# Will this change to a Trainium2 kernel pass its check?

The kernel runs 3 model parts in a row (gemma, jetmoe, whisper) on the 8 cores of one Trainium2 chip. It is written with Tile and Bass and kept as a source tree under src/, which a build step joins into one file. The check builds it, runs it in the instruction-level simulator with the race detector on, and compares the outputs with a reference. The source before the change passes.

## The change

~~~diff
--- a/src/common/sync.py
+++ b/src/common/sync.py
@@ -50,4 +50,7 @@
         if queue:
             instruction.then_inc(queue[0], 1)
         self.owed = queue[1:]
+    def settle(self, issue):
+        while self.owed:
+            self(issue())
 
--- a/src/jetmoe/body.py
+++ b/src/jetmoe/body.py
@@ -5,15 +5,15 @@
 from src.common.sync import section, shift_code
 from src.jetmoe.combine import finish_sums, hand_on, send_rows, start_sums
 from src.jetmoe.config import (
-    AHEAD, BATCHES, COMPLETE, DOWN, E, HALVES, HIDDEN, LAST, N_GROUPS, N_PIECES, SEND_BEHIND, SENDS, SHARED_AT, TB,
+    AHEAD, BATCHES, COMPLETE, DOWN, E, HALVES, HIDDEN, LAST, N_GROUPS, N_PIECES, SEND_BEHIND, SENDS, SHARED_AT, SUMS_AT, TB,
 )
 from src.jetmoe.dispatch import (
     evacuate_gathered, evacuate_half, evacuate_tile, gather_tile, norm_scales, slot_scales_prepare, sum_squares,
     transpose_tile,
 )
-from src.jetmoe.down import copy_rows, cut_windows, down_pieces, turn_windows
+from src.jetmoe.down import add_nothing, copy_rows, cut_windows, down_pieces, turn_windows
 from src.jetmoe.overflow import recompute_dense
-from src.jetmoe.plan import DOWN_BANKS, LATE
+from src.jetmoe.plan import CUT_BANKS, DOWN_BANKS, LAST_BANKS, LATE, TURN_BANKS
 from src.jetmoe.route import load_slots_in_use, load_window_starts
 from src.jetmoe.routed import activate_gate, gate_projection, multiply_up, up_projection
 from src.jetmoe.shared import (
@@ -34,7 +34,7 @@
         "transpose:1 gather:1 half:1:0:act half:1:1:dve squares:1 preload:silu",
         "products:0",
         """norms:0:2 products:1 activate:0 activate:1 resume squares:2 transpose:2 gather:2 take:2 norms:2:3 turn:0
-        products:2 turn:1 activate:2""",
+        products:2 activate:2 turn:1""",
     )
     play(k, order[step], STAGES)
     if step == TB - 1:
@@ -80,28 +80,41 @@
         done(p.sent, TB, k.s_send, k.hs_all, k.wsd, *(shared_down_bank(k, b) for b in range(2)))
         summing = [k.bank[b] for b, (first, _) in enumerate(DOWN_BANKS) if first < DOWN[0][3]]
         done(p.summed, TB, k.hid, *summing, *k.ring.read())
-def down_section(k, p):
-    with section(k.tc, "down") as done:
-        for i, groups in enumerate(BATCHES):
-            done(p.rows[groups[-1]], 2, k.y_send[i])
-        done(p.rows[N_GROUPS - 1], 2, k.yw, k.c.ident, k.hid, *k.bank)
-        last = [i for i in k.ring.last_pieces() if i >= 2 * N_PIECES + SHARED_AT]
-        for n, i in enumerate(last):
-            done(p.spent, n + 1, k.ring.slots[i % k.ring.n])
-        p.down.spent = p.spent
-        down_pieces(k, p, range(SHARED_AT, COMPLETE[0] + 2))
+def take_pieces(k, p, done, first, end):
+    last = [n for n in range(first, end) if not k.ring.has_later(2 * N_PIECES + n)]
+    for count, n in enumerate(last):
+        done(p.spent, count + 1, k.ring.slots[(2 * N_PIECES + n) % k.ring.n])
+    down_pieces(k, p, range(first, end))
+    p.settle(lambda: add_nothing(k))
+    return p.spent, len(last)
+def cut_and_copy(k, p, groups):
+    for which in (DVE, ACT):
+        for g in groups:
+            cut_windows(k, p, g, which)
+        for g in groups:
+            copy_rows(k, p, g, which)
+def rows_section(k, p):
+    with section(k.tc, "rows") as done:
+        take_pieces(k, p, done, SHARED_AT, COMPLETE[0] + 2)
         turn_windows(k, p, 0)
         turn_windows(k, p, 1)
-        down_pieces(k, p, range(COMPLETE[0] + 2, len(DOWN)))
-        turn_windows(k, p, 2)
-        turn_windows(k, p, 3)
-        for which in (DVE, ACT):
-            for groups in ((0, 1), (2, 3)):
-                for g in groups:
-                    cut_windows(k, p, g, which)
-                for g in groups:
-                    copy_rows(k, p, g, which)
+        cut_and_copy(k, p, [g for i in AHEAD for g in BATCHES[i]])
+        for i in AHEAD:
+            done(p.rows[BATCHES[i][-1]], 2, k.y_send[i])
+        done(p.rows[BATCHES[AHEAD[-1]][-1]], 2, k.yw, k.c.ident, k.hid, *k.bank)
         k.nc.gpsimd.wait_ge(k.ring.freed, SEND_BEHIND)
+def pieces_section(k, p, first, end):
+    with section(k.tc, f"pieces{first}") as done:
+        reached = take_pieces(k, p, done, first, end)
+        done(*reached, k.hid, *(k.bank[b] for b in LAST_BANKS))
+def last_section(k, p):
+    with section(k.tc, "last") as done:
+        take_pieces(k, p, done, SUMS_AT, len(DOWN))
+        for g in BATCHES[LAST]:
+            turn_windows(k, p, g)
+        cut_and_copy(k, p, BATCHES[LAST])
+        used = {b for g in BATCHES[LAST] for b in (*CUT_BANKS[g].values(), *TURN_BANKS[g])}
+        done(p.rows[N_GROUPS - 1], 2, k.yw, k.c.ident, k.hid, k.y_send[LAST], *(k.bank[b] for b in sorted(used)))
 def routed_expert(k):
     p = k.p
     gate_up_section(k, p)
@@ -121,19 +134,25 @@
     with k.tc.If(flag > 0):
         recompute_dense(k)
 def down_and_sums(k, between):
+    p = k.p
     shared_rows_exchange(k)
     k.ex_hidden.settle()
-    down_section(k, k.p)
-    k.free(*(f"slot{i}" for i in range(k.ring.n)))
-    k.finished_tiles()
+    p.down.spent = p.spent
+    rows_section(k, p)
+    k.own_tiles()
     k.rows = {i: send_rows(k, i) for i in AHEAD}
-    k.ex_root = open_exchange(k, k.finished, len(BATCHES), 0, "c")
     for i in AHEAD:
         for g in BATCHES[i]:
             start_sums(k, g)
+    pieces_section(k, p, COMPLETE[0] + 2, SUMS_AT)
+    for i in AHEAD:
         finish_batch(k, i)
         hand_on(k, i)
     k.handed = k.copied
+    last_section(k, p)
+    k.free(*(f"slot{i}" for i in range(k.ring.n)))
+    k.finished_tiles()
+    k.ex_root = open_exchange(k, k.finished, len(BATCHES), 0, "c")
     between()
     for g in BATCHES[LAST]:
         start_sums(k, g)
--- a/src/jetmoe/config.py
+++ b/src/jetmoe/config.py
@@ -29,6 +29,7 @@
 IN_SBUF = (2, 4, 6)
 DOWN = [(r, 2, 0, 10) for r in range(0, 22, 2)] + [(r, min(5, 22 - r), 10, 6) for r in range(0, 22, 5)]
 COMPLETE = (10, 10, 15, 15)
+SUMS_AT = 14
 SEND_BEHIND = 2 * N_PIECES + COMPLETE[0] + 1
 FSJ = FSL // 16
 HALVES = ((0, 6), (6, FSJ))
--- a/src/jetmoe/down.py
+++ b/src/jetmoe/down.py
@@ -3,7 +3,7 @@
 from src.common.products import take
 from src.common.ring import Sums
 from src.jetmoe.config import CAP, COMPLETE, DOWN, GROUPS, NF, N_GROUPS, PER_BANK, STRIDE, WIN, in_batch
-from src.jetmoe.plan import CUT_BANKS, DOWN_BANKS, TURN_BANKS
+from src.jetmoe.plan import CUT_BANKS, DOWN_BANKS, LAST_BANKS, TURN_BANKS
 from src.jetmoe.routed import slots_matmul
 def down_sums(k):
     return Sums(k.bank, DOWN_BANKS, CAP, STRIDE)
@@ -27,6 +27,9 @@
             w, start, last = piece[:, ts(a * cols + c, P)], fb == 0 and sums.opens(blk), fb == NF - 1
             mm = slots_matmul(k, sums[blk], w, k.hid[:, fb, :], fb == 0, start=start, stop=last)
             p.down.took(n, mm, *([ends[blk]] if last and blk in ends else ()))
+def add_nothing(k):
+    place = k.bank[LAST_BANKS[0]][:, PER_BANK * STRIDE : PER_BANK * STRIDE + 1]
+    return k.nc.tensor.matmul(place, k.c.zeros[:, 0:P], k.c.zero_columns(1), start=False, stop=False, skip_group_check=True)
 def cut_windows(k, p, g, which):
     if which not in CUT_BANKS[g]:
         return
--- a/src/jetmoe/layer.py
+++ b/src/jetmoe/layer.py
@@ -40,10 +40,11 @@
         self.hs_last = tile("last", "hs_last", [P, TURNS, 2, 16])
         self.sg_last = tile("last", "sg_last", [P, FSL], F32)
         self.s_send = tile("s_send", "s_send", [P, TB, DSL])
-    def finished_tiles(self):
+    def own_tiles(self):
         self.own = [
             self.tile("own_last" if i == LAST else "own", f"own{i}", [OWN, batch_width(i)]) for i in range(len(BATCHES))
         ]
+    def finished_tiles(self):
         self.near, self.far = [], []
         for i, in_sbuf in enumerate(IN_SBUF):
             n, rows = batch_width(i), T - in_sbuf * OWN
--- a/src/jetmoe/plan.py
+++ b/src/jetmoe/plan.py
@@ -46,6 +46,7 @@
 CUT_BANKS = ({DVE: 0, ACT: 1}, {DVE: 2, ACT: 3}, {DVE: 4}, {ACT: 5})
 TURN_BANKS = ((6, 7), (0, 1), (2, 3), (4, 5))
 SUM_BANKS = ({DVE: 2, ACT: 3}, {DVE: 6, ACT: 7}, {ACT: 0}, {ACT: 1})
+LAST_BANKS = (4, 5)
 LATE_BANKS = (0, 1)
 LATE, KEPT = ("own", "small", "y_recv_last", "y_send_last"), ("near", "next", "own_last")
 
--- a/src/schedule.py
+++ b/src/schedule.py
@@ -44,14 +44,14 @@
     jetmoe_body.routed_expert(moe)
     text = Whisper(program, program.outs[2], moe.following[0:TEXT_TOKENS, :])
     with program.tc.manual_schedule():
-        jetmoe_body.down_and_sums(moe, lambda: whisper_body.first_stages(text))
+        jetmoe_body.down_and_sums(moe, lambda: (whisper_body.first_stages(text), store_rows(gemma)))
         gemma.map.close()
         moe.map.let_go(*(bank for bank in range(N_BANKS) if bank not in LATE_BANKS))
         moe.free(*(region for region in moe.map.regions if region not in (*LATE, *KEPT)))
         whisper_body.token_path(
             text, moe.handed, lambda: jetmoe_body.finish_last(moe),
             [lambda: collect(moe, AHEAD), lambda: collect(moe, (LAST,))],
-            [lambda: (store_rows(gemma), store_moe(moe, AHEAD)), lambda: store_moe(moe, (LAST,))],
+            [lambda: store_moe(moe, AHEAD), lambda: store_moe(moe, (LAST,))],
         )
 def feed(moe, slots, pieces=None, **how):
     moe.slots(*slots)
~~~

## Review

Nothing has been read yet beyond the change itself, which splits the down section into three sections and interleaves the sums. This look opens src/jetmoe/body.py to ask how the old order ran and where each section stands.

~~~text
$ cat -n src/jetmoe/body.py | sed -n '1,80p'
1	from src.common.exchange import open_exchange
2	from src.common.hw import ACT, AF, DVE, N_BANKS, N_CORES, P, POOL
3	from src.common.order import play
4	from src.common.ring import Reader
5	from src.common.sync import section, shift_code
6	from src.jetmoe.combine import finish_sums, hand_on, send_rows, start_sums
7	from src.jetmoe.config import (
8	    AHEAD, BATCHES, COMPLETE, DOWN, E, HALVES, HIDDEN, LAST, N_GROUPS, N_PIECES, SEND_BEHIND, SENDS, SHARED_AT, TB,
9	)
10	from src.jetmoe.dispatch import (
11	    evacuate_gathered, evacuate_half, evacuate_tile, gather_tile, norm_scales, slot_scales_prepare, sum_squares,
12	    transpose_tile,
13	)
14	from src.jetmoe.down import copy_rows, cut_windows, down_pieces, turn_windows
15	from src.jetmoe.overflow import recompute_dense
16	from src.jetmoe.plan import DOWN_BANKS, LATE
17	from src.jetmoe.route import load_slots_in_use, load_window_starts
18	from src.jetmoe.routed import activate_gate, gate_projection, multiply_up, up_projection
19	from src.jetmoe.shared import (
20	    shared_activate, shared_down_bank, shared_down_products, shared_gather_send, shared_products, shared_rows_exchange,
21	    shared_turn, take_shared_rows,
22	)
23	LEAP = {DVE: 0, ACT: 140, POOL: 190}
24	def preload(k, function):
25	    k.nc.scalar.preload_act_table(dict(silu=AF.Silu)[function])
26	STAGES = dict(
27	    preload=preload, resume=lambda k: k.resume(), squares=sum_squares, transpose=transpose_tile, gather=gather_tile, take=evacuate_tile, half=evacuate_half,
28	    norms=norm_scales, prepare_scales=slot_scales_prepare, gathered=evacuate_gathered,
29	    products=shared_products, activate=shared_activate, turn=shared_turn, load_slots=load_slots_in_use,
30	)
31	def early_tiles(k, step):
32	    order = (
33	        "squares:0 transpose:0 gather:0 take:0",
34	        "transpose:1 gather:1 half:1:0:act half:1:1:dve squares:1 preload:silu",
35	        "products:0",
36	        """norms:0:2 products:1 activate:0 activate:1 resume squares:2 transpose:2 gather:2 take:2 norms:2:3 turn:0
37	        products:2 turn:1 activate:2""",
38	    )
39	    play(k, order[step], STAGES)
40	    if step == TB - 1:
41	        k.hidden = shared_gather_send(k, 0)
42	def last_tile(k):
43	    order = """
44	        squares:3 transpose:3 gather:3 half:3:0:dve norms:3:4 half:3:1:dve turn:2 products:3 gathered prepare_scales
45	    """
46	    play(k, order, STAGES)
47	    k.hidden += shared_gather_send(k, 1)
48	def connect_hidden(k):
49	    k.hidden_tiles()
50	    landings = [tile for _, _, landing in k.beside for tile in landing]
51	    sends = len(HALVES) * len(HIDDEN) + len(k.beside)
52	    k.ex_hidden = open_exchange(k, [k.hs_all, *landings], sends, 1, "b", patient=False)
53	def connect(k, following):
54	    k.received_tiles(following)
55	    remote = [k.s_recv, *k.y_recv, k.following]
56	    k.ex = open_exchange(k, remote, SENDS, 1, "a", patient=False)
57	def shared_expert(k):
58	    play(k, "load_slots", STAGES)
59	def gate_up_section(k, p):
60	    nc = k.nc
61	    with section(k.tc, "gate_up") as done:
62	        k.shape_reg = nc.tensor.shape_register(0)
63	        nc.tensor.move_shape([k.shape_reg], [[(1, k.n_slots)]])
64	        shared_activate(k, TB - 1, p)
65	        gate_projection(k, p)
66	        activate_gate(k, p)
67	        up_projection(k, p)
68	        multiply_up(k, p)
69	        used = [k.hsT[-1], k.hs_last, k.sg_last, k.rstd, k.c.ident, k.rs_wide, k.pick, k.slot_rstd]
70	        done(p.tile3, 4, *used, k.hid, *k.bank, *k.ring.read())
71	        done(p.upped, N_BANKS, k.sg, k.hT)
72	def down_start_section(k, p):
73	    with section(k.tc, "down_start") as done:
74	        p.down = Reader(k.ring, k.nc.tensor, p, 2 * N_PIECES, len(DOWN), P)
75	        down_pieces(k, p, range(SHARED_AT))
76	        k.nc.tensor.wait_ge(p.upped, N_BANKS)
77	        for b in range(TB):
78	            shared_down_products(k, p, b)
79	        take_shared_rows(k, p)
80	        done(p.sent, TB, k.s_send, k.hs_all, k.wsd, *(shared_down_bank(k, b) for b in range(2)))
~~~

The first lines of body.py show the early-tile order and the first sections. This look opens src/common/sync.py to ask what section, done, owed and the counters behind the new settle method do.

~~~text
$ cat -n src/common/sync.py | sed -n '1,80p'
1	from contextlib import contextmanager
2	from concourse import mybir
3	from src.common.hw import SP, engine
4	class Semaphores:
5	    def __init__(self, tc):
6	        self.tc, self.held = tc, {}
7	    def get(self, name):
8	        if name not in self.held:
9	            self.held[name] = self.tc.alloc_semaphore(name)
10	        return self.held[name]
11	    def ring(self, name, n):
12	        return [self.get(f"{name}{i}") for i in range(n)]
13	    def engines(self, *names):
14	        return [self.get(f"by_{name}") for name in names]
15	@contextmanager
16	def section(tc, name, after=None):
17	    listed = {}
18	    def done(sem, value, *tiles):
19	        listed.setdefault((sem, value), []).extend(tile[:] for tile in tiles)
20	    with tc.tile_critical(name=name, done=listed) as inner:
21	        if after is not None:
22	            start_after(tc, inner, after)
23	        yield done
24	def start_after(tc, instruction, earlier, reason="(no reason given)"):
25	    info = mybir.DependencyInfo(mybir.DependencyClass.Sync, mybir.DependencyReason.DATA)
26	    tc.add_manual_dep(instruction, earlier.ins.name, info, reason=reason)
27	def no_wait(tc, later, earlier, reason):
28	    tc.declare_no_dep(later.ins, earlier.ins, reason=reason)
29	def shift_code(nc, nops):
30	    for which, (n, tile) in nops.items():
31	        waiter = engine(nc, which)
32	        for _ in range(n):
33	            waiter.keepalive_nop([waiter.lower_ap(tile[:])])
34	def look_back(nc, *spent, on=SP):
35	    waiter = engine(nc, on)
36	    waiter.keepalive_nop([waiter.lower_ap(tile[:]) for tile in spent])
37	def in_turn(completed, jobs, first=0):
38	    for n, (on, issue, sem) in enumerate(jobs):
39	        on.wait_ge(completed, first + n + 1)
40	        issue().then_inc(sem, 1)
41	class Signals:
42	    def __init__(self, sems, *names, **rings):
43	        self.owed = []
44	        for name in names:
45	            setattr(self, name, sems.get(name))
46	        for name, n in rings.items():
47	            setattr(self, name, sems.ring(name, n))
48	    def __call__(self, instruction, *sems):
49	        queue = [*self.owed, *sems]
50	        if queue:
51	            instruction.then_inc(queue[0], 1)
52	        self.owed = queue[1:]
~~~

The first lines of body.py show that the Reader is made at line 74 of body.py with k.ring, p and len(DOWN). This look opens src/common/ring.py to ask what has_later, last_pieces, freed and took do.

~~~text
$ cat -n src/common/ring.py | sed -n '1,80p'
1	from math import prod
2	from typing import NamedTuple
3	from src.common.hw import ts
4	from src.common.sync import section
5	class Piece(NamedTuple):
6	    src: object
7	    shape: tuple
8	class Ring:
9	    def __init__(self, program, n, pieces):
10	        self.tc, self.nc, sems = program.tc, program.nc, program.sems
11	        self.fed, self.freed, self.issued = sems.ring("fed", n), sems.get("freed"), sems.get("issued")
12	        self.n, self.pieces, self.slots = n, list(pieces), {}
13	        self.parts = [1] * len(self.pieces)
14	        self.used = {}
15	    def feed(self, name, numbers, after=None, parts=1):
16	        sync = self.nc.sync
17	        with section(self.tc, name, after) as done:
18	            done(self.issued, 1, *(self.slots[slot] for slot in sorted({i % self.n for i in numbers})))
19	            sync.sem_inc(self.issued, 1)
20	            for i in numbers:
21	                if i >= self.n:
22	                    sync.wait_ge(self.freed, i - self.n + 1)
23	                src, shape = self.pieces[i]
24	                dst, self.parts[i], width = self._place(i, shape), parts, shape[-1] // parts
25	                for n in range(parts):
26	                    at = (slice(None),) * len(shape) + (ts(n, width),)
27	                    sync.dma_start(out=dst[at], in_=src[at]).then_inc(self.fed[i % self.n], 16)
28	    def _place(self, i, shape):
29	        dst = self.slots[i % self.n][:, 0 : prod(shape)]
30	        return dst.rearrange("p (a d) -> p a d", a=shape[0]) if len(shape) == 2 else dst
31	    def wait(self, engine, i):
32	        engine.wait_ge(self.fed[i % self.n], 16 * sum(self.parts[i % self.n : i + 1 : self.n]))
33	    def piece(self, i):
34	        self.used[i % self.n] = self.slots[i % self.n]
35	        return self.slots[i % self.n]
36	    def read(self):
37	        used, self.used = list(self.used.values()), {}
38	        return used
39	    def has_later(self, i):
40	        return i + self.n < len(self.pieces)
41	    def last_pieces(self):
42	        return [i for i in range(len(self.pieces)) if not self.has_later(i)]
43	class Sums:
44	    def __init__(self, banks, spans, width, stride):
45	        self.banks, self.spans, self.width, self.stride = banks, spans, width, stride
46	    def find(self, n):
47	        return next((b, n - first) for b, (first, count) in enumerate(self.spans) if first <= n < first + count)
48	    def opens(self, n):
49	        return self.find(n)[1] == 0
50	    def completes(self, n):
51	        b, place = self.find(n)
52	        return place == self.spans[b][1] - 1
53	    def __getitem__(self, n):
54	        b, place = self.find(n)
55	        return self.banks[b][:, place * self.stride : place * self.stride + self.width]
56	    def all_of(self, b):
57	        columns = self.banks[b][:, 0 : self.spans[b][1] * self.stride]
58	        return columns.rearrange("p (a s) -> p a s", s=self.stride)[:, :, 0 : self.width]
59	def spans(count, per_bank):
60	    return [(first, min(per_bank, count - first)) for first in range(0, count, per_bank)]
61	class Reader:
62	    def __init__(self, ring, engine, signal, first, pieces, block, spent=None):
63	        self.ring, self.engine, self.signal, self.first, self.spent = ring, engine, signal, first, spent
64	        self.left = [prod(ring.pieces[first + n].shape) // block for n in range(pieces)]
65	        self.waited = 0
66	    def piece(self, n):
67	        while self.waited <= n:
68	            self.ring.wait(self.engine, self.first + self.waited)
69	            self.waited += 1
70	        return self.ring.piece(self.first + n)
71	    def took(self, n, instruction, *sems):
72	        self.left[n] -= 1
73	        if self.left[n] == 0:
74	            sems = [*sems, self.ring.freed]
75	            if self.spent is not None and not self.ring.has_later(self.first + n):
76	                sems.append(self.spent)
77	        self.signal(instruction, *sems)
~~~

The first lines of body.py import the down pieces, windows and row copies from src/jetmoe/down.py. This look asks which banks, semaphores and engines those functions use, on which the new order of the sections depends.

~~~text
$ cat -n src/jetmoe/down.py | sed -n '1,80p'
1	import concourse.bass as bass
2	from src.common.hw import ACT, BF16, DVE, N_CORES, P, engine, ts
3	from src.common.products import take
4	from src.common.ring import Sums
5	from src.jetmoe.config import CAP, COMPLETE, DOWN, GROUPS, NF, N_GROUPS, PER_BANK, STRIDE, WIN, in_batch
6	from src.jetmoe.plan import CUT_BANKS, DOWN_BANKS, TURN_BANKS
7	from src.jetmoe.routed import slots_matmul
8	def down_sums(k):
9	    return Sums(k.bank, DOWN_BANKS, CAP, STRIDE)
10	def down_order(n):
11	    _, rows, col, cols = DOWN[n]
12	    groups = [GROUPS[g] for g in range(N_GROUPS) if COMPLETE[g] == n]
13	    spans = [range(first - col, first - col + count) for first, count in groups] or [range(cols)]
14	    return [(a, c) for span in spans for a in range(rows) for c in span]
15	def down_pieces(k, p, pieces):
16	    seen, sums = 0, down_sums(k)
17	    for n in pieces:
18	        row, _, col, cols = DOWN[n]
19	        piece = p.down.piece(n)
20	        ends = {sum(GROUPS[g]) - 1: p.full[g] for g in range(N_GROUPS) if COMPLETE[g] == n}
21	        for a, c in down_order(n):
22	            fb, blk = row + a, col + c
23	            need = max(sums.find(blk)[0], fb // PER_BANK) + 1
24	            if n <= COMPLETE[0] and need > seen:
25	                k.nc.tensor.wait_ge(p.upped, need)
26	                seen = need
27	            w, start, last = piece[:, ts(a * cols + c, P)], fb == 0 and sums.opens(blk), fb == NF - 1
28	            mm = slots_matmul(k, sums[blk], w, k.hid[:, fb, :], fb == 0, start=start, stop=last)
29	            p.down.took(n, mm, *([ends[blk]] if last and blk in ends else ()))
30	def cut_windows(k, p, g, which):
31	    if which not in CUT_BANKS[g]:
32	        return
33	    b, sums = CUT_BANKS[g][which], down_sums(k)
34	    at, n = DOWN_BANKS[b]
35	    engine(k.nc, which).wait_ge(p.full[g], 1)
36	    for c in range(N_CORES):
37	        src = sums.all_of(b)[:, :, bass.ds(k.start_of[c], WIN)].rearrange("p a (u r) -> p a u r", u=2)
38	        last = take(k.nc, which, k.yw[:, at : at + n, :, c, :], src)
39	    last.then_inc(p.cut[g], 1)
40	def turn_windows(k, p, g):
41	    nc = k.nc
42	    first, n = GROUPS[g]
43	    nc.tensor.wait_ge(p.cut[g], len(CUT_BANKS[g]))
44	    if g and TURN_BANKS[g] == TURN_BANKS[g - 1]:
45	        nc.tensor.wait_ge(p.rows[g - 1], 2)
46	    for u, b in enumerate(TURN_BANKS[g]):
47	        tb = k.bank[b][:].bitcast(BF16)
48	        for a in range(n):
49	            mm = nc.tensor.transpose(tb[:, ts(a, P)], k.yw[:, first + a, u].rearrange("p s r -> p (s r)"), k.c.ident[:])
50	            p(mm, *[p.turned[g]] * (a == n - 1))
51	def copy_rows(k, p, g, which):
52	    _, n = GROUPS[g]
53	    u = (DVE, ACT).index(which)
54	    engine(k.nc, which).wait_ge(p.turned[g], u + 1)
55	    i, at = in_batch(g)
56	    src, dst = k.bank[TURN_BANKS[g][u]][:].bitcast(BF16)[:, 0 : n * P], k.y_send[i][:, u, at : at + n * P]
57	    take(k.nc, which, dst, src).then_inc(p.rows[g], 1)
~~~

The first lines of body.py import DOWN_BANKS from src/jetmoe/plan.py, where the change adds LAST_BANKS. This look asks which bank each down block, cut, turn and sum takes.

~~~text
$ cat -n src/jetmoe/plan.py | sed -n '1,80p'
1	from src.common.arena import SLOT, area
2	from src.common.hw import ACT, DVE
3	REGIONS = dict(
4	    gates=area("A", 4416, 160),
5	    small=area("H1", 0, 2 * SLOT),
6	    ws=area("D2", 4608, 11264),
7	    hT=area("D0 D1", 20992, 5376),
8	    last=area("C", 2 * SLOT, 1088),
9	    more=area("H2", 4096, 640),
10	    xT=area("D0 D1", 26368, 8192),
11	    hsT=area("F", 13824, 4608),
12	    hsT_last=area("D0 D1", 34560, 1536),
13	    s_send=area("D2", 2 * SLOT, 2048),
14	    hs_all=area("F", 0, 11264),
15	    next=area("F", 11264, 2560),
16	    s_recv=area("H2", 0, 4096),
17	    y_recv=area("A B", 0, 5120),
18	    y_recv_last=area("A B", 5120, 3072),
19	    near=area("E", 0, 8704),
20	    own=area("H2", 19520, 2560),
21	    own_last=area("H2", 22720, 1536),
22	    sg=area("H2", 4736, 14784),
23	    hid=area("D0 D1", 26368, 7392),
24	    yw=area("D2", SLOT, SLOT),
25	    y_send=area("F G", 13920, 5120),
26	    y_send_last=area("F G", 24576, 3072),
27	    slot0=area("H1", 2 * SLOT, SLOT),
28	    slot1=area("C", 0, SLOT),
29	    slot2=area("C", SLOT, SLOT),
30	    slot3=area("D0", 0, SLOT),
31	    slot4=area("D3", 0, SLOT),
32	    slot5=area("D3", SLOT, SLOT),
33	    slot6=area("H0", 0, SLOT),
34	    slot7=area("H0", SLOT, SLOT),
35	    slot8=area("H0", 2 * SLOT, SLOT),
36	    slot9=area("D2", 0, SLOT),
37	    slot10=area("D2", SLOT, SLOT),
38	    slot11=area("E", 0, SLOT),
39	    slot12=area("D0", SLOT, SLOT),
40	    slot13=area("G", 0, SLOT),
41	    dense=area("C"),
42	    dense_w=area("H1", 2 * SLOT, SLOT),
43	)
44	BANKS = dict(route=6, weigh=7)
45	DOWN_BANKS = ((0, 3), (3, 3), (6, 2), (8, 2), (10, 3), (13, 3))
46	CUT_BANKS = ({DVE: 0, ACT: 1}, {DVE: 2, ACT: 3}, {DVE: 4}, {ACT: 5})
47	TURN_BANKS = ((6, 7), (0, 1), (2, 3), (4, 5))
48	SUM_BANKS = ({DVE: 2, ACT: 3}, {DVE: 6, ACT: 7}, {ACT: 0}, {ACT: 1})
49	LATE_BANKS = (0, 1)
50	LATE, KEPT = ("own", "small", "y_recv_last", "y_send_last"), ("near", "next", "own_last")
~~~

In src/common/ring.py, took increments freed and, for a piece without a successor, spent; the new take_pieces restarts its spent count at 1 in each of three sections on one p.spent. Hazards: that count, and bank 4 under add_nothing. Is a done count of tile_critical absolute or relative to the section? Which page in docs describes the done argument, and where?

~~~text
$ grep -rnE 'tile_critical|done=' docs
(library or docs, not printed)
~~~

The grep points to docs/trainium-docs/programming-models/02-tile.md, where line 147 says that values count from a section's entry, so a shared semaphore is allowed. What does the page demand of done, of earlier sections still running, and of the kernel's own waits?

~~~text
$ cat -n docs/trainium-docs/programming-models/02-tile.md | sed -n '116,170p'
(library or docs, not printed)
~~~

The page showed that listed counts start at the section's entry, that the body must add exactly the largest value, and that the drains stay if done omits a tensor which the context writes or which alloc_sbuf_tensor_at placed. add_nothing reads k.c.zeros, which the new done lists do not name. What else does the page at lines 171 to 190 require of sections and of a tensor left out of done?

~~~text
$ cat -n docs/trainium-docs/programming-models/02-tile.md | sed -n '171,200p'
(library or docs, not printed)
~~~

The page (line 169) leaves it to the kernel to order the instructions of a section's body. What are SHARED_AT, N_PIECES, BATCHES, AHEAD, LAST, PER_BANK and STRIDE in src/jetmoe/config.py, which fix the spent counts and the banks?

~~~text
$ cat -n src/jetmoe/config.py | sed -n '1,75p'
1	from src.common.hw import EIGHT, N_CORES, P
2	T = 512
3	TB = T // P
4	D = 2048
5	ND = D // P
6	E = 8
7	F = 2816
8	NF = F // P
9	FS = 1408
10	FSL = FS // N_CORES
11	OWN = T // N_CORES
12	ROWS = OWN // TB
13	EPS = 1e-5
14	CAP = 168
15	WIN = 32
16	STRIDE = 170
17	PER_BANK = 3
18	UNIT = 2048
19	PIECE = 2 * UNIT
20	N_PIECES = ND * F // PIECE
21	BLOCKS_PER_PIECE = PIECE // P
22	RING = 14
23	SHARED_AT = 6
24	BANKWISE = 3
25	GROUPS = ((0, 6), (6, 4), (10, 3), (13, 3))
26	N_GROUPS = len(GROUPS)
27	BATCHES = ((0,), (1,), (2, 3))
28	AHEAD, LAST = (0, 1), 2
29	IN_SBUF = (2, 4, 6)
30	DOWN = [(r, 2, 0, 10) for r in range(0, 22, 2)] + [(r, min(5, 22 - r), 10, 6) for r in range(0, 22, 5)]
31	COMPLETE = (10, 10, 15, 15)
32	SEND_BEHIND = 2 * N_PIECES + COMPLETE[0] + 1
33	FSJ = FSL // 16
34	HALVES = ((0, 6), (6, FSJ))
35	TURNS = HALVES[0][1]
36	HIDDEN = ((0, 2), (2, 3), (3, TB))
37	DSL = D // N_CORES
38	SENDS = 1 + len(BATCHES) + 2
39	def batch_columns(i):
40	    first, (last, n) = GROUPS[BATCHES[i][0]][0], GROUPS[BATCHES[i][-1]]
41	    return slice(first * P, (last + n) * P)
42	def batch_width(i):
43	    return batch_columns(i).stop - batch_columns(i).start
44	def in_batch(g):
45	    i = next(i for i, groups in enumerate(BATCHES) if g in groups)
46	    return i, GROUPS[g][0] * P - batch_columns(i).start
47	def input_shard_spec() -> dict[str, tuple]:
48	    return {
49	        "w_gate": (EIGHT, None, None),
50	        "w_up": (EIGHT, None, None),
51	        "w_down": (EIGHT, None, None),
52	        "w_sg": (None, EIGHT),
53	        "w_su": (None, EIGHT),
54	        "w_sd": (None, EIGHT),
55	    }
~~~

N_PIECES is 16*2816/4096 = 11, so the ring holds 22+16 = 38 pieces; with RING = 14 the last feed waits for 24 freed, inside pieces below SHARED_AT = 6. Thus feeds do not wait on the new sections. Open: in the last section add_nothing writes bank 4 while DVE may be cutting bank 4. What do the docs say on one PSUM bank shared by a PE write and another engine's read?

~~~text
$ grep -rnE '(same|one|a|shared) (PSUM )?bank.*(PE|matmul|read|write|race|fault)|zero region|pending.zero|start=False' docs
(library or docs, not printed)
~~~

The grep points to docs/trainium-docs/memories/02-psum.md: line 11 counts simultaneous accesses of two engines to one bank and quadrant, reads too, as a collision, and lines 166 to 170 give the simulator's model. Does the race detector report an unordered PE write and DVE read of different columns of one bank?

~~~text
$ cat -n docs/trainium-docs/memories/02-psum.md | sed -n '183,214p'
(library or docs, not printed)
~~~

The page (line 206) says the detector raises PsumBankConflict for unordered accesses of two engines to one bank and quadrant, whatever the bytes. In the last section's body the DVE cut of bank 4 waits for full[2] (down.py line 35), and add_nothing follows on PE; cut is awaited at src/jetmoe/down.py line 43, after add_nothing. The conflict needs add_nothing to run on PE in the last section, with freed and spent still owed. Does slots_matmul, which down.py imports from src/jetmoe/routed.py, add any wait on cut or any other order on PE?

~~~text
$ cat -n src/jetmoe/routed.py | sed -n '1,30p'
1	from src.common.hw import AF, ALU, N_BANKS, P, ts
2	from src.common.products import combine
3	from src.common.ring import Reader, Sums, spans
4	from src.common.sync import in_turn
5	from src.jetmoe.config import (
6	    BANKWISE, BLOCKS_PER_PIECE, CAP, ND, NF, N_PIECES, PER_BANK, STRIDE, TB,
7	)
8	from src.jetmoe.dispatch import slot_scales
9	from src.jetmoe.shared import shared_turn
10	def slots_matmul(k, out, lhsT, rhs, first, **how):
11	    if not first:
12	        out, rhs = (ap.shape_from_register(k.shape_reg) for ap in (out, rhs))
13	    return k.nc.tensor.matmul(out, lhsT, rhs, skip_group_check=True, **how)
14	class Projection:
15	    def __init__(self, k, p, phase):
16	        self.k, self.p, self.phase, self.sums = k, p, phase, hidden_sums(k)
17	        self.reader = Reader(k.ring, k.nc.tensor, p, phase * N_PIECES, N_PIECES, P)
18	    def run(self, order, before=()):
19	        k, p, sums, before = self.k, self.p, self.sums, dict(before)
20	        for j, f in order:
21	            i, at = divmod(j * NF + f, BLOCKS_PER_PIECE)
22	            piece = self.reader.piece(i)
23	            before.pop((j, f), lambda: None)()
24	            start, last = j == 0 and sums.opens(f), j == ND - 1
25	            mm = slots_matmul(k, sums[f], piece[:, ts(at, P)], k.hT[:, j, :], j == 0, start=start, stop=last)
26	            self.reader.took(i, mm, *[p.filled] * (last and sums.completes(f)))
27	        assert not before
28	def hidden_sums(k):
29	    return Sums(k.bank, spans(NF, PER_BANK), CAP, STRIDE)
30	def gate_projection(k, p):
~~~

slots_matmul adds no wait: it only issues a matmul. So in the last section the printed lines show no order between the DVE cut of bank 4 and the two add_nothing matmuls on the same bank. The question handed to the check: does the race detector report that pair, or does the unlisted zeros tile or something else stop the kernel first?

## Verdict

1. The change splits the down section into three; after the pieces, settle pays owed increments with add_nothing, a PE matmul onto bank 4, column 3*170 = 510.
2. Before, turn_windows paid them after its wait on cut (down.py 43, 50).
3. Piece 15 completes groups 2 and 3. Block 12 signals full[2]; the last matmul, of block 15, takes full[3] and leaves freed and spent owed (ring.py 71-77, sync.py 48-52). Two add_nothing matmuls follow in the last section.
4. In the section's body DVE waits for full[2], then reads bank 4 (CUT_BANKS[2], down.py 35-38). PE waits for cut[2] only in turn_windows, after settle; slots_matmul adds no wait. Tile adds no wait from one instruction of a section's body to another. The detector reports unordered accesses of two engines to one bank and quadrant, whatever the bytes: this fires.
5. Closed: spent counts start at each section's entry (6, 2, 2). The last feed needs 38-14 = 24 freed, before piece 6 of the down list. Groups 0 and 1 sum in banks 2, 3, 6, 7. In the rows section piece 11 has opened bank 4 and no cut reads it.
6. Open: zeros is in none of the new done lists, so drains likely return, with a warning; a hang from them is less likely. They do not order step 4.

Forecast: data race.

## The check

~~~text
tile_stack_gemma_jetmoe_whisper_b.py: 50 modules, 3286 lines
E   concourse.bass_interp.WorkerRaceCondition: Worker process crashed during simulation: 1 (exit code 1), 2 (exit code 1), 3 (exit code 1), 6 (exit code 1), 7 (exit code 1), 8 (exit code 1)
E   Worker 1 raised bass_rust.PsumBankConflict: PSUM bank conflict (core 0): PE WRITE(jetmoe_held_123_4446) and the earlier DVE READ(jetmoe_held_123_4446) both use PSUM bank 4, partitions 0-31, and nothing orders them: the earlier instruction is DVE instruction #316 and engine PE is only synchronized with DVE instructions through #313. Two engines may not access one 2048-byte PSUM bank within the same 32-partition quadrant at the same time, reads included and whether or not their bytes overlap (here partitions 0-127 on DVE and 0-127 on PE): the bank is one single-ported RAM per partition and the hardware does not arbitrate. On trn2 the NEFF runs to completion and NRT reports TRAINIUM_NC_ERROR_TYPE_PSUM_COLLISION (NRT_EXEC_COMPLETED_WITH_ERR, code 1004), a colliding read can return corrupted data and a colliding Activation or DVE write is mostly dropped; measured for every pairing of a PE write, an Activation read or write and a DVE read or write in one block, clean across quadrants and across banks. Order the two with a semaphore wait, or put them on different banks. (neuron-cc's sch
E   Prior Instruction I-6902 : DVE TensorCopy wait:S[spent]>=8 out=[dt.bfloat16@jetmoe_yw_6514_set+2560:[[4096, 128], [128, 6], [1, 16]]] in=[dt.float32@jetmoe_held_123_4446_set:[[512, 128], [170, 3], [1, 32]]]  layer=timed_kernel
E   Current Instruction I-6885 :  PE Matmult out=[dt.float32@jetmoe_held_123_4446_set+510:[[512, 128], [1, 1]]] in=[dt.bfloat16@shared_zeros_352_set:[[256, 128], [1, 1]], dt.bfloat16@shared_zeros_352_set:[[256, 128], [1, 128]]] start_tensor_calc=False stop_tensor_calc=False tile_size=(128, 128) tile_position=(0, 0)  update:S[freed]++1 layer=timed_kernel
E   Prior READ AP: PhysicalAccessPattern(ap=[[512, 128], [170, 3], [1, 32]], offset=0, dtype=dt.float32, dynamic_ap_info=None, memref='jetmoe_held_123_4446', memsetref='jetmoe_held_123_4446_set', shape_register=None, bass_ap=None)
E   Current WRITE AP: PhysicalAccessPattern(ap=[[512, 128], [1, 1]], offset=510, dtype=dt.float32, dynamic_ap_info=None, memref='jetmoe_held_123_4446', memsetref='jetmoe_held_123_4446_set', shape_register=None, bass_ap=None)
E   Prior Instruction Traceback:
E     File "test_sim_stack_gemma_jetmoe_whisper_b.py", line 1161, in test_tile_stack_gemma_jetmoe_whisper_b
E       _rtest()
E     File "test_sim_stack_gemma_jetmoe_whisper_b.py", line 867, in test_tile_stack_gemma_jetmoe_whisper_b
E       _ret = tile_stack_gemma_jetmoe_whisper_b_kernel(tc, ins, outs)
E     File "src/main.py:11, in tile_stack_gemma_jetmoe_whisper_b_kernel
E       schedule__schedule(common_program__Program(tc, ins, outs, sbuf, psum))
E     File "src/schedule.py:47, in schedule__schedule
E       jetmoe_body__down_and_sums(moe, lambda: (whisper_body__first_stages(text), gemma_down__store(gemma)))
E     File "src/jetmoe/body.py:152, in jetmoe_body__down_and_sums
E       jetmoe_body__last_section(k, p)
E     File "src/jetmoe/body.py:115, in jetmoe_body__last_section
E       jetmoe_body__cut_and_copy(k, p, jetmoe_config__BATCHES[jetmoe_config__LAST])
E     File "src/jetmoe/body.py:93, in jetmoe_body__cut_and_copy
E       jetmoe_down__cut_windows(k, p, g, which)
E     File "src/jetmoe/down.py:41, in jetmoe_down__cut_windows
E       last = common_products__take(k.nc, which, k.yw[:, at : at + n, :, c, :], src)
E     File "src/common/products.py:17, in common_products__take
E       return common_hw__engine(nc, which).tensor_copy(dst, src)
E   Current Instruction Traceback:
E     File "test_sim_stack_gemma_jetmoe_whisper_b.py", line 1161, in test_tile_stack_gemma_jetmoe_whisper_b
E       _rtest()
E     File "test_sim_stack_gemma_jetmoe_whisper_b.py", line 867, in test_tile_stack_gemma_jetmoe_whisper_b
E       _ret = tile_stack_gemma_jetmoe_whisper_b_kernel(tc, ins, outs)
E     File "src/main.py:11, in tile_stack_gemma_jetmoe_whisper_b_kernel
E       schedule__schedule(common_program__Program(tc, ins, outs, sbuf, psum))
E     File "src/schedule.py:47, in schedule__schedule
E       jetmoe_body__down_and_sums(moe, lambda: (whisper_body__first_stages(text), gemma_down__store(gemma)))
E     File "src/jetmoe/body.py:152, in jetmoe_body__down_and_sums
E       jetmoe_body__last_section(k, p)
E     File "src/jetmoe/body.py:112, in jetmoe_body__last_section
E       jetmoe_body__take_pieces(k, p, done, jetmoe_config__SUMS_AT, len(jetmoe_config__DOWN))
E     File "src/jetmoe/body.py:88, in jetmoe_body__take_pieces
E       p.settle(lambda: jetmoe_down__add_nothing(k))
...
E       p.settle(lambda: jetmoe_down__add_nothing(k))
E     File "src/jetmoe/down.py:32, in jetmoe_down__add_nothing
E       return k.nc.tensor.matmul(place, k.c.zeros[:, 0:common_hw__P], k.c.zero_columns(1), start=False, stop=False, skip_group_check=True)
E   (The other workers' errors are in this exception's `raised`, and on stderr.)
1 failed
~~~

## Finding the cause

The run answered the earlier question: the detector stops on PE matmul I-6885 and DVE copy I-6902 in bank 4, in the last section, as the printed lines led to. This patch keeps settle for the middle section, where no turn follows the pieces. Does the kernel pass when turn_windows pays the owed increments in the other two?

PsumBankConflict names a PE write at column 510 of bank 4, from add_nothing, and a DVE read of bank 4, from cut_windows of group 2. In the last section the matmul of block 12 in piece 15 raises full[2], which releases that DVE cut. The matmul of block 15 carries full[3] and leaves freed and spent owed. The line p.settle in take_pieces, added by the change, then issues add_nothing on LAST_BANKS[0] = 4 before turn_windows makes PE wait for cut[2], so nothing orders the two. Before the change the first transposes carried owed increments, behind the wait for cut. Two of the three sections still turn windows after their pieces, so settle is needed in pieces_section, which ends without a turn.

~~~diff
--- a/src/jetmoe/body.py
+++ b/src/jetmoe/body.py
@@ -85,7 +85,6 @@
     for count, n in enumerate(last):
         done(p.spent, count + 1, k.ring.slots[(2 * N_PIECES + n) % k.ring.n])
     down_pieces(k, p, range(first, end))
-    p.settle(lambda: add_nothing(k))
     return p.spent, len(last)
 def cut_and_copy(k, p, groups):
     for which in (DVE, ACT):
@@ -106,6 +105,7 @@
 def pieces_section(k, p, first, end):
     with section(k.tc, f"pieces{first}") as done:
         reached = take_pieces(k, p, done, first, end)
+        p.settle(lambda: add_nothing(k))
         done(*reached, k.hid, *(k.bank[b] for b in LAST_BANKS))
 def last_section(k, p):
     with section(k.tc, "last") as done:
~~~

The conflict in bank 4 goes, since the transposes of group 2 in bank 2 carry freed and spent after the wait for cut[2]. All spent counts stay 6, 2 and 2, so the kernel likely passes; the zeros tile left out of done is the remaining doubt.

~~~text
tile_stack_gemma_jetmoe_whisper_b.py: 50 modules, 3286 lines
Relative error of output 0 in the simulator: 8.000e-03
Relative error of output 1 in the simulator: 9.048e-03
Relative error of output 2 in the simulator: 1.020e-02
1 passed
~~~

The fix was run again with one part left out at a time (lines of the changed kernel):
- src/jetmoe/body.py:88: needed; without it: E   concourse.bass_interp.WorkerRaceCondition: Worker process crashed during simulation: 1 (exit code 1), 2 (exit code 1), 3 (exit code 1), 4 (exit code 1), 5 (exit code 1), 6 (exit code 1), 7 (exit c
- src/jetmoe/body.py:109: needed; without it: E   AssertionError: tile_critical(done=...) (traced at src/common/sync.py:20): the body adds 1 to Sem168 (spent), but done= lists 2

## Why

In the last section of src/jetmoe/body.py, the last matmul of block 12 raises full[2], for which the DVE cut of bank 4 waits. The last matmul of block 15 carries full[3] and leaves freed and spent owed. The change's settle then issued add_nothing, a PE write to column 510 of bank 4, before turn_windows waits for cut[2]. The run reported PsumBankConflict for that write, carrying freed, against a DVE read of bank 4. With settle moved into pieces_section alone, the kernel passed.

For piece 15's owed freed and spent, the order that held, before the change and in the version that passed, put them on group 2's transposes behind the wait for cut[2]; the order that failed put them on bank 4 matmuls ahead of that wait.

Read before the verdict: src/jetmoe/body.py:1-80, src/common/sync.py:1-80, src/common/ring.py:1-80, src/jetmoe/down.py:1-80, src/jetmoe/plan.py:1-80, docs/trainium-docs/programming-models/02-tile.md:116-170, docs/trainium-docs/programming-models/02-tile.md:171-200, src/jetmoe/config.py:1-75, docs/trainium-docs/memories/02-psum.md:183-214, src/jetmoe/routed.py:1-30.
